# Will this change to a Trainium2 kernel pass its check?

The kernel runs 3 model parts in a row (gemma270, modernb, openelm) on the 8 cores of one Trainium2 chip. It is written with Tile and Bass and kept as a source tree under src/, which a build step joins into one file. The check builds it, runs it in the instruction-level simulator with the race detector on, and compares the outputs with a reference. The source before the change passes.

## The change

~~~diff
--- a/src/openelm/plan.py
+++ b/src/openelm/plan.py
@@ -55,8 +55,8 @@
         self.vals = past(k, "v_past")
         def rows(n, width):
             return plan("e_w" + n, [P, CH, width], groups(ins["openelm_w_" + n][:, :], EACH), view=grouped(EACH))
+        self.o = plan("e_wo", [P, QT, D], blocks(ins["openelm_w_o"][:, :]))
         self.q, self.k, self.v = rows("q", 768), rows("k", 192), rows("v", 192)
-        self.o = plan("e_wo", [P, QT, D], blocks(ins["openelm_w_o"][:, :]))
         self.gate, self.up = rows("gate", HIDDEN), rows("up", HIDDEN)
         down = ins["openelm_w_down"]
         self.down = plan("e_wdown", [P, HT - 1, D], blocks(down[: P * (HT - 1), :]))
--- a/src/schedule.py
+++ b/src/schedule.py
@@ -180,6 +180,7 @@
     store_y0(k)
     m_mlp.gate(k, w)
     k.stream.free(w.gate, w.up)
+    k.stream.send(2)
     m_mlp.down(k, w)
     k.stream.free(w.down)
 def store_y0(k):
@@ -201,7 +202,8 @@
     e_qkv.values(k, w)
     e_attn.score(k)
     e_attn.soft(k)
-    nc.sync.dma_start(k.outs[1][:, :], k.m.y1[:, :, :].rearrange("r p f -> (r p) f"))
+    for r in range(8):
+        nc.sync.dma_start(k.outs[1][64 * r : 64 * r + 64, :], k.m.y1[r, :, :])
     e_attn.mix(k, w)
     e_out.project(k, w)
     k.x.gather("every", (pl.every[:], pl.send[:], "R p f -> S p R f", {}))
~~~

## Review

The change reorders the plan of e_wo before q, k and v, adds a stream.send(2) after the gate's free, and splits the y1 store in eight. This listing asks which lines of src/ name the stream and where its class may lie.

~~~text
$ grep -rnE 'stream|class .*Stream' src
src/modernb/plan.py:3:from src.common.stream import blocks, grouped, groups, packed
src/modernb/plan.py:45:            return k.stream.plan("m_w" + name, [P, rows // P, cols], split(k.ins["modernb_w_" + name][:, :]))
src/modernb/plan.py:49:        self.down = k.stream.plan("m_wdown", [P, HT, D], groups(k.ins["modernb_w_down"][:, :], EACH), view=grouped(EACH))
src/schedule.py:6:from src.common.stream import Stream
src/schedule.py:16:        self.stream = Stream(self)
src/schedule.py:44:    k.stream.send(3)
src/schedule.py:84:    k.stream.free(w.k, w.v, w.q)
src/schedule.py:85:    k.stream.send(behind=[pl.keys[l][B], pl.vals[l][B]])
src/schedule.py:90:    k.stream.free(w.o)
src/schedule.py:91:    k.stream.send()
src/schedule.py:104:    k.stream.free(w.gate, w.up)
src/schedule.py:105:    k.stream.send(1 if l == 0 else 2)
src/schedule.py:113:    k.stream.free(w.down)
src/schedule.py:157:    k.stream.send(behind=[k.m.own, k.m.halo])
src/schedule.py:169:    k.stream.free(w.k, w.q, w.v)
src/schedule.py:170:    k.stream.send()
src/schedule.py:178:    k.stream.free(w.o)
src/schedule.py:179:    k.stream.send()
src/schedule.py:182:    k.stream.free(w.gate, w.up)
src/schedule.py:184:    k.stream.free(w.down)
src/schedule.py:197:    k.stream.send(behind=[pl.last])
src/gemma/plan.py:3:from src.common.stream import grouped, groups, packed
src/gemma/plan.py:66:            return k.stream.plan(f"g{layer}_{name}", shape, groups(src, each), view=grouped(each)) if each else k.stream.plan(f"g{layer}_{name}", shape, packed(src))
src/common/stream.py:10:class Stream:
src/common/stream.py:13:        self.sems = [k.tc.alloc_semaphore(f"stream{i}") for i in range(RING)]
src/common/stream.py:36:        with self.k.tc.tile_critical(name=f"stream{self.sent}", done=table):
src/openelm/plan.py:3:from src.common.stream import blocks, grouped, groups
src/openelm/plan.py:51:    return k.stream.plan("e_" + name, [P, PAIRS, KT * 64], src, rows=ROWS)
src/openelm/plan.py:54:        ins, plan = k.ins, k.stream.plan
~~~

The listing showed the class at src/common/stream.py line 10 and the sends and frees in src/schedule.py. This read asks how plan, send and free choose slots, semaphores and order, and what an argument of 2 does.

~~~text
$ cat -n src/common/stream.py | sed -n '1,80p'
1	from src.common.arena import BF16
2	RING, PIECE, WINDOW = 8, 5 * 1024, 3
3	class Load:
4	    def __init__(self, tensor, dst, src, span):
5	        self.tensor, self.dst, self.src, self.span = tensor, dst, src, span
6	    def pieces(self):
7	        count = self.dst.shape[1]
8	        step = max(1, PIECE * count // (self.span.stop - self.span.start))
9	        return [slice(i, min(i + step, count)) for i in range(0, count, step)]
10	class Stream:
11	    def __init__(self, k):
12	        self.k, self.shelf, self.loads, self.sent, self.piece, self.live = k, k.arena.shelf["ring"], [], 0, 0, {}
13	        self.sems = [k.tc.alloc_semaphore(f"stream{i}") for i in range(RING)]
14	    def plan(self, name, shape, src, rows=None, view=None):
15	        size = 2
16	        for n in shape[1:]:
17	            size *= n
18	        if self.shelf.at + size > self.shelf.end:
19	            self.shelf.reopen()
20	        first = self.shelf.at
21	        tensor = self.shelf.put(name, shape, BF16)
22	        self.loads.append(Load(tensor, view(tensor[:]) if view else tensor[:rows], src, range(first, self.shelf.at)))
23	        return tensor
24	    def ready(self, most):
25	        out = []
26	        for load in self.loads[self.sent : self.sent + (most or len(self.loads))]:
27	            if any(load.span.start < other.stop and other.start < load.span.stop for other in self.live.values()):
28	                break
29	            self.live[load.tensor.name] = load.span
30	            out.append(load)
31	        return out
32	    def send(self, most=None, behind=()):
33	        nc, loads, table, under_way = self.k.nc, self.ready(most), {}, []
34	        if not loads:
35	            return
36	        with self.k.tc.tile_critical(name=f"stream{self.sent}", done=table):
37	            if behind:
38	                nc.sync.keepalive_nop([nc.sync.lower_ap(t[:]) for t in behind])
39	            for load in loads:
40	                for piece in load.pieces():
41	                    if len(under_way) >= WINDOW:
42	                        nc.sync.wait_ge(*under_way[-WINDOW])
43	                    sem = self.sems[self.piece % RING]
44	                    under_way.append((sem, 16 * sum(sem is other for other, _ in under_way) + 16))
45	                    nc.sync.dma_start(load.dst[:, piece], load.src[:, piece]).then_inc(sem, 16)
46	                    table[under_way[-1]] = [load.tensor[:]]
47	                    self.piece += 1
48	                self.sent += 1
49	            table[under_way[-1]].extend(t[:] for t in behind)
50	    def free(self, *tensors):
51	        for tensor in tensors:
52	            del self.live[tensor.name]
53	def packed(matrix, rows=128):
54	    return matrix.rearrange("(p c) n -> p c n", p=rows)
55	def blocks(matrix, rows=128):
56	    return matrix.rearrange("(c p) n -> p c n", p=rows)
57	def groups(matrix, each, rows=128):
58	    return matrix.rearrange("(c p e) n -> p c e n", p=rows, e=each)
59	def grouped(each):
60	    return lambda t: t.rearrange("p (c e) n -> p c e n", e=each)
~~~

The first listing showed k.stream.plan in src/openelm/plan.py, called at line 51 and bound to a local name at line 54. This read asks what is planned there, in which order, and with which shapes and rows.

~~~text
$ cat -n src/openelm/plan.py | sed -n '1,80p'
1	from src.common.arena import F32, P
2	from src.common.gains import Gains
3	from src.common.stream import blocks, grouped, groups
4	from src.openelm.config import ALL, CH, COLS, D, EACH, HIDDEN, HT, KT, KV, NT, OWN, PAIRS, QT, ROWS, SENT
5	class Plan:
6	    def __init__(self, k):
7	        wire, work, side, const = (k.arena.shelf[n].put for n in ("wire", "work", "side", "const"))
8	        self.raw = side("e_raw", [ALL, 512], F32)
9	        self.pick = const("e_pick", [ALL, OWN])
10	        self.tail = const("e_tail", [1, P + KT * COLS])
11	        self.angles = side("e_angles", [2, 4, 32])
12	        self.turn = const("e_turn", [P, 2], F32)
13	        self.norm = Gains(k, "e_norm", ["openelm_g_a"], D, EACH, 0.0, D**0.5, "cache")
14	        self.norm2 = Gains(k, "e_norm2", ["openelm_g_m"], D, EACH, 0.0, D**0.5, "cache")
15	        self.qnorm = Gains(k, "e_qnorm", ["openelm_g_qn"], P, 1, 0.0, 8.0 * 0.125, "cache")
16	        self.knorm = Gains(k, "e_knorm", ["openelm_g_kn"], P, 1, 0.0, 8.0, "cache")
17	        k.arena.shelf["cache"].reopen()
18	        self.keys = k.arena.shelf["cache"].put("e_keys", [P, PAIRS, KT // 2, P])
19	        self.q2 = side("e_q2", [P, OWN, KV, 2, 4])
20	        self.last = wire("e_last", [ALL, 768])
21	        k.arena.shelf["work"].reopen()
22	        self.x = work("e_x", [P, CH, OWN], F32)
23	        self.sq = work("e_sq", [P, CH, OWN])
24	        self.rs = work("e_rs", [P, OWN], F32)
25	        self.xr = work("e_xr", [P, CH, OWN], F32)
26	        self.h = work("e_h", [P, CH, OWN])
27	        self.qk, self.qksq, self.q = (work("e_" + n, [P, NT, OWN]) for n in ("qk", "qksq", "q"))
28	        self.rqk, self.qt, self.qu = (work("e_" + n, [P, NT, OWN], F32) for n in ("rqk", "qt", "qu"))
29	        self.vt = work("e_vt", [P, 2, OWN])
30	        self.v = work("e_v", [OWN, KV, 2, 64])
31	        self.top = work("e_top", [ROWS + 1, COLS])
32	        self.m = work("e_m", [COLS, 1], F32)
33	        self.diag = work("e_diag", [COLS, COLS])
34	        self.low = work("e_low", [ROWS + 1, COLS], F32)
35	        self.soft = work("e_soft", [ROWS + 1, PAIRS, KT, 4], F32)
36	        self.p = work("e_p", [ROWS + 1, PAIRS, KT, 4])
37	        self.inv = work("e_inv", [P, COLS], F32)
38	        self.head = work("e_head", [P, OWN, KV, 4])
39	        self.mix = work("e_mix", [P, QT, OWN])
40	        self.x1 = work("e_x1", [P, CH, OWN], F32)
41	        self.send = work("e_send", [P, SENT], F32)
42	        self.every = wire("e_every", [P, 8, SENT], F32)
43	        self.gate = work("e_gate", [P, HT, ALL])
44	        self.hid = side("e_hid", [P, HT, ALL])
45	        self.part = work("e_part", [P, CH * ALL])
46	        self.parts = wire("e_parts", [P, 8, CH * ALL])
47	        self.y = work("e_y", [P, CH, ALL])
48	        self.rows = work("e_rows", [ALL, D])
49	def past(k, name):
50	    src = k.ins["openelm_" + name][:, :, :, :].rearrange("b k (p t) d -> p (b k) (t d)", p=ROWS)
51	    return k.stream.plan("e_" + name, [P, PAIRS, KT * 64], src, rows=ROWS)
52	class Weights:
53	    def __init__(self, k):
54	        ins, plan = k.ins, k.stream.plan
55	        self.vals = past(k, "v_past")
56	        def rows(n, width):
57	            return plan("e_w" + n, [P, CH, width], groups(ins["openelm_w_" + n][:, :], EACH), view=grouped(EACH))
58	        self.q, self.k, self.v = rows("q", 768), rows("k", 192), rows("v", 192)
59	        self.o = plan("e_wo", [P, QT, D], blocks(ins["openelm_w_o"][:, :]))
60	        self.gate, self.up = rows("gate", HIDDEN), rows("up", HIDDEN)
61	        down = ins["openelm_w_down"]
62	        self.down = plan("e_wdown", [P, HT - 1, D], blocks(down[: P * (HT - 1), :]))
63	        self.down2 = plan("e_wdown2", [P, 1, D], blocks(down[HIDDEN - P :, :]))
~~~

A send takes the next loads in plan order, up to its count if one is given, and stops at the first whose span overlaps a live one; lines 52 to 63 of src/openelm/plan.py fix the order of values, q, k, v, wo. Hazards: changed ring offsets, a send blocked by live spans, y1 store order. Where is the ring placed and what else lies on it?

~~~text
$ grep -rnE 'ring|kpast|reopen|Weights\(|\bRING\b' src
src/modernb/plan.py:7:        k.arena.shelf["work"].reopen()
src/schedule.py:20:        self.gw = [plan.Weights(self, l) for l in range(2)]
src/schedule.py:21:        self.m, self.mw = m_plan.Plan(self), m_plan.Weights(self)
src/schedule.py:22:        self.kpast = e_plan.past(self, "k_past")
src/schedule.py:23:        self.e, self.ew = e_plan.Plan(self), e_plan.Weights(self)
src/schedule.py:195:        cache.transpose(k, k.kpast, i)
src/common/arena.py:11:    "ring": (108 * 1024, 99 * 1024 + 512),
src/common/arena.py:19:    def reopen(self):
src/common/stream.py:2:RING, PIECE, WINDOW = 8, 5 * 1024, 3
src/common/stream.py:12:        self.k, self.shelf, self.loads, self.sent, self.piece, self.live = k, k.arena.shelf["ring"], [], 0, 0, {}
src/common/stream.py:13:        self.sems = [k.tc.alloc_semaphore(f"stream{i}") for i in range(RING)]
src/common/stream.py:19:            self.shelf.reopen()
src/common/stream.py:43:                    sem = self.sems[self.piece % RING]
src/openelm/plan.py:17:        k.arena.shelf["cache"].reopen()
src/openelm/plan.py:21:        k.arena.shelf["work"].reopen()
src/build.py:6:module's names by string (globals(), getattr on a module), assignments to another module's names.
~~~

The ring shelf stands at line 11 of src/common/arena.py, at 108 * 1024 with 99 * 1024 + 512, and src/common/stream.py line 19 reopens it. What do put and reopen do with at and end, and what shelves border the ring?

~~~text
$ cat -n src/common/arena.py | sed -n '1,60p'
1	from concourse import mybir
2	F32, BF16 = mybir.dt.float32, mybir.dt.bfloat16
3	WIDTH = {F32: 4, BF16: 2}
4	P = 128
5	MAP = {
6	    "const": (0, 4 * 1024),
7	    "wire": (4 * 1024, 32 * 1024),
8	    "work": (36 * 1024, 44 * 1024),
9	    "side": (80 * 1024, 18 * 1024),
10	    "cache": (98 * 1024, 10 * 1024),
11	    "ring": (108 * 1024, 99 * 1024 + 512),
12	}
13	PSUM = (2, 2, 1, 1, 1, 1)
14	class Shelf:
15	    def __init__(self, arena, name):
16	        self.arena, self.name = arena, name
17	        first, size = MAP[name]
18	        self.first, self.at, self.end = arena.base + first, arena.base + first, arena.base + first + size
19	    def reopen(self):
20	        self.at = self.first
21	    def put(self, name, shape, dtype=BF16):
22	        size = WIDTH[dtype]
23	        for n in shape[1:]:
24	            size *= n
25	        here = self.at
26	        self.at = here + (size + 31) // 32 * 32
27	        assert self.at <= self.end, f"shelf {self.name} is full at {name}: {self.at - self.end} bytes over"
28	        return self.arena.at(name, shape, dtype, here)
29	class Arena:
30	    def __init__(self, nc):
31	        self.nc = nc
32	        total = max(first + size for first, size in MAP.values())
33	        self.base = (nc.sbuf_base + 63) // 64 * 64
34	        nc.alloc_sbuf_tensor("slab", [P, self.base - nc.sbuf_base + total], mybir.dt.uint8)
35	        self.shelf = {name: Shelf(self, name) for name in MAP}
36	        self.bank = []
37	        for size in PSUM:
38	            tensor = nc.alloc_psum_tensor(f"psum{len(self.bank)}", [P, 512 * size], F32)
39	            self.bank += [Bank(tensor, i) for i in range(size)]
40	    def at(self, name, shape, dtype, offset):
41	        return self.nc.alloc_sbuf_tensor_at(name, list(shape), dtype, offset=offset)
42	class Bank:
43	    def __init__(self, psum, i):
44	        self.psum, self.first = psum, 512 * i
45	    def __getitem__(self, _):
46	        return self.psum[:]
47	def wide(bank, dims, at=0):
48	    return cut(bank.psum[:, bank.first + at :], dims)
49	def half(bank, dims):
50	    return cut(bank.psum[:, bank.first : bank.first + 512].bitcast(BF16), dims)
51	def cut(ap, dims):
52	    size = 1
53	    for n in dims:
54	        size *= n
55	    ap = ap[:, :size]
56	    if len(dims) == 1:
57	        return ap
58	    names = "abcde"[: len(dims)]
59	    return ap.rearrange(f"p ({' '.join(names)}) -> p {' '.join(names)}", **dict(zip(names, dims)))
~~~

Lines 19 to 28 of src/common/arena.py showed that put places a tensor at the running offset with 32-byte rounding and no overlap test; cache borders the ring at 108 * 1024. What sizes do the config constants give the ring tensors?

~~~text
$ grep -rnE = src/openelm/config.py
1:D, CH, EACH = 1536, 12, 4
2:OWN, ALL = 3, 24
3:QT, KV = 6, 3
4:NT = QT + 2
5:ROWS, KT = 120, 8
6:PAIRS = OWN * KV
7:COLS = PAIRS * 4
8:HIDDEN, HT = 448, 4
9:SENT = CH * OWN // 2 + CH * OWN
10:EPS = 1e-6
11:CACHE = (4, 6, 0, 2)
12:ENTER = (0, 1)
13:QKV, VALS, SUMS, TURNED, SWAPPED = 2, 3, 4, 5, 6
14:SCORE, TOP, SPREAD, TOTAL, MIX, BOTH = 0, 1, 2, 3, 4, 5
15:OUT, NORM = 7, 6
16:GATE, DOWN, SUM, FINAL = (0, 1), 2, 3, (4, 5)
~~~

The same lines left the sizes of modernb's ring tensors open. What does src/modernb/plan.py plan on the ring, and in which order?

~~~text
$ cat -n src/modernb/plan.py | sed -n '1,60p'
1	from src.common.arena import BF16, F32, P
2	from src.common.gains import Gains
3	from src.common.stream import blocks, grouped, groups, packed
4	from src.modernb.config import ALL, CH, D, EACH, HALO, HT, OWN, PAIRS, RUNS
5	class Plan:
6	    def __init__(self, k):
7	        k.arena.shelf["work"].reopen()
8	        work, side, const, wire = (k.arena.shelf[n].put for n in ("work", "side", "const", "wire"))
9	        self.odd = side("m_odd", [P, 5, 80])
10	        self.hand = side("m_hand", [80, D])
11	        self.own, self.halo = wire("m_own", [OWN, D]), wire("m_halo", [HALO, D])
12	        self.raw = {OWN: self.own, HALO: self.halo}
13	        self.turns = {OWN: side("m_turns_own", [OWN, 2, P]), HALO: side("m_turns_halo", [HALO, 2, P])}
14	        self.cos, self.sin = side("m_cos", [P, ALL]), side("m_sin", [P, ALL])
15	        self.q = side("m_q", [P, PAIRS, P])
16	        self.band = const("m_band", [P, ALL])
17	        self.places = side("m_places", [P, 2 * ALL + 1], F32)
18	        self.norm = Gains(k, "m_norm", ["modernb_g_a"], D, CH, 0.0, 1.0, "cache")
19	        self.norm2 = Gains(k, "m_norm2", ["modernb_g_m"], D, CH, 0.0, D**0.5, "cache")
20	        self.stat = {OWN: work("m_stat_own", [OWN, 16], F32), HALO: work("m_stat_halo", [HALO, 16], F32)}
21	        self.flat = {OWN: work("m_flat_own", [OWN, D]), HALO: work("m_flat_halo", [HALO, D])}
22	        self.x = work("m_x", [P, CH, OWN], F32)
23	        self.h = work("m_h", [P, CH, ALL])
24	        self.kb, self.kt, self.ku = (work("m_" + n, [P, PAIRS, ALL]) for n in ("kb", "kt", "ku"))
25	        self.k = work("m_k", [P, PAIRS, ALL])
26	        self.qb, self.qt, self.qu = (work("m_" + n, [P, PAIRS, OWN]) for n in ("qb", "qt", "qu"))
27	        self.v = [work(f"m_v{i}", [P, D]) for i in range(2)]
28	        self.p = [work(f"m_p{i}", [P, 2, ALL]) for i in range(RUNS)]
29	        self.pt = [work(f"m_pt{i}", [P, PAIRS, P]) for i in range(2)]
30	        self.diag = [work(f"m_diag{i}", [P, 2, P]) for i in range(RUNS)]
31	        self.soft = [work(f"m_soft{i}", [P, 4, 2], F32) for i in range(RUNS)]
32	        self.mix = work("m_mix", [P, PAIRS, OWN])
33	        self.xb = work("m_xb", [P, CH, OWN])
34	        self.c, self.sq = work("m_c", [P, CH, OWN], F32), work("m_sq", [P, CH, OWN])
35	        self.cg, self.rs = work("m_cg", [P, CH, OWN], F32), work("m_rs", [P, OWN], F32)
36	        self.h2 = work("m_h2", [P, CH, OWN])
37	        self.gel = [work(f"m_gel{i}", [P, 3, OWN]) for i in range(2)]
38	        self.hid = work("m_hid", [P, HT, OWN])
39	        self.y = work("m_y", [P, CH, OWN])
40	        self.rows = work("m_rows", [OWN, D])
41	        self.y1 = k.nc.dram_tensor("y1_all", [8, OWN, D], BF16)
42	class Weights:
43	    def __init__(self, k):
44	        def plan(name, rows, cols, split=packed):
45	            return k.stream.plan("m_w" + name, [P, rows // P, cols], split(k.ins["modernb_w_" + name][:, :]))
46	        self.k, self.q, self.v = (plan(n, D, D) for n in "kqv")
47	        self.o = plan("o", D, D, blocks)
48	        self.gate, self.up = plan("gate", D, 1152), plan("up", D, 1152)
49	        self.down = k.stream.plan("m_wdown", [P, HT, D], groups(k.ins["modernb_w_down"][:, :], EACH), view=grouped(EACH))
~~~

The ring's running offset also depends on the loads of gemma, which src/schedule.py line 20 plans first. What does src/gemma/plan.py plan on the ring, with which shapes?

~~~text
$ cat -n src/gemma/plan.py | sed -n '1,80p'
1	from src.common.arena import BF16, F32, P
2	from src.common.gains import Gains
3	from src.common.stream import grouped, groups, packed
4	from src.gemma.config import CH, D, EACH, GROUPS, HALVES, HEADS, HT
5	class Tokens:
6	    def __init__(self, k, g):
7	        self.g, self.n = g, g.n
8	    def early(self, work):
9	        n, s = self.n, "_" + self.g.name
10	        self.turns = work("g_turns" + s, [n, 2, P])
11	        self.cos = work("g_cos" + s, [P, n])
12	        self.sin = work("g_sin" + s, [P, 2, n])
13	        self.kg = work("g_kg" + s, [P, HALVES, n])
14	        self.ksq = work("g_ksq" + s, [P, HALVES, n])
15	        self.kt = work("g_kt" + s, [P, HALVES, n], F32)
16	        self.ku = work("g_ku" + s, [P, HALVES, n], F32)
17	        self.rk = work("g_rk" + s, [P, n], F32)
18	        self.ks = work("g_ks" + s, [P, HALVES, n])
19	        self.vs = work("g_vs" + s, [n, 256])
20	        self.q = work("g_q" + s, [P, HALVES, n // 32, HEADS, 32])
21	        self.rq = work("g_rq" + s, [P, n // 32], F32)
22	        self.mix = work("g_mix" + s, [P, HALVES, HEADS, n])
23	    def late(self, shelf):
24	        work, n, s = shelf.put, self.n, "_" + self.g.name
25	        self.sq = work("g_sq" + s, [P, CH, n])
26	        self.rs = work("g_rs" + s, [P, n], F32)
27	        self.y = work("g_y" + s, [P, CH, n], F32)
28	        self.h = work("g_h" + s, [P, CH, n])
29	        self.x = work("g_x" + s, [P, CH, n], F32)
30	        self.rows = shelf.arena.shelf["side"].put("g_rows" + s, [n, D])
31	        back = shelf.at
32	        self.qg = work("g_qg" + s, [P, HALVES, HEADS, n])
33	        self.qsq = work("g_qsq" + s, [P, HALVES, n // 32, HEADS, 32])
34	        self.qt = work("g_qt" + s, [P, HALVES, HEADS, n])
35	        self.qu = work("g_qu" + s, [P, HALVES, HEADS, n])
36	        end, shelf.at = shelf.at, back
37	        self.gel = [work(f"g_gel{i}" + s, [P, HT // self.g.turns, n]) for i in range(2)]
38	        self.hid = work("g_hid" + s, [P, HT, n])
39	        assert shelf.at <= end
40	        shelf.at = end
41	class Plan:
42	    def __init__(self, k):
43	        work, wire, const = (k.arena.shelf[n].put for n in ("work", "wire", "const"))
44	        self.tok = {g: Tokens(k, g) for g in GROUPS}
45	        self.p = [work(f"g_p{i}", [P, 1280]) for i in range(2)]
46	        self.pt = [work(f"g_pt{i}", [P, 10, P]) for i in range(2)]
47	        self.diag = [work(f"g_diag{i}", [P, P]) for i in range(2)]
48	        self.stat = [work(f"g_stat{i}", [P, 16], F32) for i in range(2)]
49	        for t in self.tok.values():
50	            t.early(work)
51	        for t in self.tok.values():
52	            t.late(k.arena.shelf["work"])
53	        self.keys = [{g: wire(f"g_keys{l}_{g.name}", [P, 8, HALVES, g.n]) for g in GROUPS} for l in range(2)]
54	        self.vals = [{g: wire(f"g_vals{l}_{g.name}", [P, g.n // 16, 256]) for g in GROUPS} for l in range(2)]
55	        self.y0 = k.nc.dram_tensor("y0_all", [8, 160, D], BF16)
56	        self.causal = const("g_causal", [P, 256])
57	        self.places = k.arena.shelf["side"].put("g_places", [P, 257], F32)
58	        self.norm = Gains(k, "g_norm", ["gemma270_g_" + n for n in ("a", "a2", "m", "m2")], D, CH, 1.0, D**0.5)
59	        self.qnorm = Gains(k, "g_qnorm", ["gemma270_g_qn"], 256, 1, 0.0, 16.0 * 0.0625)
60	        self.knorm = Gains(k, "g_knorm", ["gemma270_g_kn"], 256, 1, 0.0, 16.0)
61	class Weights:
62	    def __init__(self, k, layer):
63	        def plan(name, rows, cols, each=None):
64	            src = k.ins["gemma270_w_" + name][layer, :, :]
65	            shape = [P, rows // P, cols]
66	            return k.stream.plan(f"g{layer}_{name}", shape, groups(src, each), view=grouped(each)) if each else k.stream.plan(f"g{layer}_{name}", shape, packed(src))
67	        self.k, self.v, self.q = plan("k", D, 256), plan("v", D, 256), plan("q", D, 1024)
68	        self.o = plan("o", 1024, D, HALVES)
69	        self.gate, self.up, self.down = plan("gate", D, 2048), plan("up", D, 2048), plan("down", 2048, D, EACH)
~~~

The four files gave the shapes and plan order; frees name modernb and gemma weights, and kpast occurs at src/schedule.py lines 22 and 195 alone. Candidate hazard: shifted e_wdown2 may overlap the still live e_k_past. What values do D, CH, HT and EACH take?

~~~text
$ grep -rnE '^[A-Z].*\b(D|CH|HT|EACH|HALVES|GROUPS|OWN|HALO|ALL|P)\b.* = ' src
src/modernb/config.py:1:D, CH = 768, 6
src/modernb/config.py:3:HT, EACH = 9, 3
src/modernb/config.py:5:OWN, HALO = 64, 128
src/gemma/config.py:1:D, CH = 640, 5
src/gemma/config.py:2:HEADS, HALVES = 4, 2
src/openelm/config.py:1:D, CH, EACH = 1536, 12, 4
src/openelm/config.py:2:OWN, ALL = 3, 24
src/openelm/config.py:8:HIDDEN, HT = 448, 4
~~~

The reads so far showed the e_wdown2 plan at src/openelm/plan.py line 63, and not its users. Which lines read w.down2, w.down, w.vals and w.o, and does any line touch live or free outside the stream file?

~~~text
$ grep -rnE 'down2|w\.vals|\.live|w\.o\b|w\.(q|k|v|down|gate|up)\b' src
src/modernb/mlp.py:17:            for bank, wt in zip(own, (w.gate, w.up)):
src/modernb/mlp.py:21:                if wt is w.gate:
src/modernb/mlp.py:30:        s.ends(pe=[w.gate, w.up, pl.h2, *banks], act=[banks[0], banks[2], *pl.gel], dve=[banks[1], banks[3], *pl.gel, pl.hid])
src/modernb/mlp.py:38:                mm = nc.tensor.matmul(y[:, m, :], w.down[:, i, m::CH], pl.hid[:, i, :], start=i == 0, stop=i == HT - 1)
src/modernb/mlp.py:45:        s.ends(pe=[w.down, pl.hid, pl.y, c.eye, by, br], dve=[pl.x, pl.y, pl.rows, by, br])
src/modernb/qkv.py:17:                    mm = nc.tensor.matmul(pk[:, j, :], w.k[:, ch, at : at + 128], pl.h[:, ch, :], start=ch == 0, stop=ch == CH - 1)
src/modernb/qkv.py:29:        s.ends(pe=[w.k, pl.h, pl.kb, k.turn64, *raw, *rot], act=[pl.kb, *raw], pool=[pl.kb, pl.kt, pl.cos], dve=[pl.kt, pl.ku, pl.k, pl.sin, *rot])
src/modernb/qkv.py:37:                mm = nc.tensor.matmul(pq[:, i, :], w.q[:, ch, 128 * i : 128 * i + 128], pl.h[:, ch, HALO:], start=ch == 0, stop=ch == CH - 1)
src/modernb/qkv.py:49:        s.ends(pe=[w.q, pl.h, pl.qb, k.turn64, raw, rot], act=[pl.qb, raw], dve=[pl.qb, pl.qt, pl.qu, pl.q, pl.cos, pl.sin, rot])
src/modernb/qkv.py:57:                mm = nc.tensor.matmul(pv, pl.h[:, ch, 64 * tile : 64 * tile + 128], w.v[:, ch, 384 * i : 384 * i + 384], start=ch == 0, stop=ch == CH - 1)
src/modernb/qkv.py:60:        s.ends(pe=[w.v, pl.h, *banks], act=[v, *banks])
src/modernb/out.py:14:                mm = nc.tensor.matmul(y[:, m, :], w.o[:, i, m::CH], pl.mix[:, i, :], start=i == 0, stop=i == PAIRS - 1)
src/modernb/out.py:27:            pe=[w.o, pl.mix, pl.xb, pl.sq, c.ones, by, bm, bs],
src/schedule.py:84:    k.stream.free(w.k, w.v, w.q)
src/schedule.py:90:    k.stream.free(w.o)
src/schedule.py:104:    k.stream.free(w.gate, w.up)
src/schedule.py:113:    k.stream.free(w.down)
src/schedule.py:169:    k.stream.free(w.k, w.q, w.v)
src/schedule.py:178:    k.stream.free(w.o)
src/schedule.py:182:    k.stream.free(w.gate, w.up)
src/schedule.py:184:    k.stream.free(w.down)
src/gemma/proj.py:7:    pairs = [(w.o[:, 2 * h + e, :], t.mix[:, e, h, :]) for h in range(HEADS) for e in range(HALVES)]
src/gemma/proj.py:8:    project(k, f"g{l}_out_{t.g.name}", t, OUT[t.g], pairs, [w.o, t.mix], range(CH))
src/gemma/proj.py:10:    pairs = [(w.down[:, i, :], t.hid[:, i, :]) for i in range(HT)]
src/gemma/proj.py:11:    project(k, f"g{l}_down_{t.g.name}{chunks[0]}", t, DOWN[t.g], pairs, [w.down, t.hid], chunks)
src/gemma/query.py:17:                    mm = nc.tensor.matmul(pq[:, h, :], w.q[:, ch, at : at + 128], t.h[:, ch, :], start=ch == 0, stop=ch == CH - 1)
src/gemma/query.py:31:            pe=[w.q, t.h, *banks],
src/gemma/kv.py:15:                mm = nc.tensor.matmul(pk[:, e, :], w.k[:, ch, 128 * e : 128 * e + 128], t.h[:, ch, :], start=ch == 0, stop=ch == CH - 1)
src/gemma/kv.py:18:            mm = nc.tensor.matmul(pv, t.h[:, ch, :], w.v[:, ch, :], start=ch == 0, stop=ch == CH - 1)
src/gemma/kv.py:38:            pe=[w.k, w.v, t.h, t.ksq, c.ones, bk, bv, bs],
src/gemma/gate.py:11:        for bank, wt in zip(banks, (w.gate, w.up)):
src/gemma/gate.py:18:        s.ends(pe=[w.gate, w.up, t.h, *banks])
src/common/stream.py:12:        self.k, self.shelf, self.loads, self.sent, self.piece, self.live = k, k.arena.shelf["ring"], [], 0, 0, {}
src/common/stream.py:27:            if any(load.span.start < other.stop and other.start < load.span.stop for other in self.live.values()):
src/common/stream.py:29:            self.live[load.tensor.name] = load.span
src/common/stream.py:52:            del self.live[tensor.name]
src/openelm/mlp.py:15:        for dst, wt in ((pg, w.gate), (pu, w.up)):
src/openelm/mlp.py:20:            if wt is w.gate:
src/openelm/mlp.py:27:        s.ends(pe=[w.gate, w.up, pl.every, *banks], act=[pl.gate, banks[0]], dve=[pl.gate, pl.hid, banks[1]])
src/openelm/mlp.py:34:                wt = (w.down[:, i] if i < HT - 1 else w.down2[:, 0])[:, columns(m, EACH)]
(50 lines in all)
~~~

Line 34 of src/openelm/mlp.py reads w.down2 as the last chunk, without testing that it was sent, and frees name w tensors alone, so e_k_past stays live once sent. No line so far showed what happens on a read of an SBUF tensor that was not written. Which lines of lib/concourse define the rule of a check on uninitialized reads?

~~~text
$ grep -rnE 'check_uninitialized|ninitialized.?[Rr]ead|uninitialized' lib/concourse
(library or docs, not printed)
~~~

The library grep pointed to lib/concourse/bass_interp_rust.pyi lines 453 to 465. What does it say of uninitialized reads, per byte or per tensor?

~~~text
$ cat -n lib/concourse/bass_interp_rust.pyi | sed -n '425,500p'
(library or docs, not printed)
~~~

The stub lib/concourse/bass_interp_rust.pyi lines 461 to 465 describe a flag, on by default: while it is on, reading bytes that are unwritten, or that another tensor wrote last, raises. Ring offsets: e_k_past 59904 to 69120 (69120 = 59904 + 9*512*2); changed e_wdown2 58368 to 61440.

## Verdict

1. The change plans e_wo before q, k, v, adds send(2) after modernb's gate, and splits the y1 store.
2. Offsets from ring start, size 101888 (arena.py 11). Gemma layer 1 wraps at q: 10240+10240+20480*3=81920. m_wk, m_wq add 9216 each to 100352; m_wv wraps; 9216*2+13824*3=59904. e_k_past is 59904-69120, values end at 78336.
3. Before: q ended at 96768, k at 101376, v wrapped; 4608+18432+10752*2+9216+3072=56832, below e_k_past.
4. Now wo ends at 96768 and q wraps: 18432+4608*2+10752*2+9216=58368, so e_wdown2 is 58368-61440 and overlaps e_k_past by 1536 bytes.
5. e_k_past goes out earlier in plan order, and no stream.free in src/ names it. ready() (stream.py 26-28) therefore breaks at e_wdown2 in schedule.py 197's send, the last one; it is never loaded.
6. openelm/mlp.py 34 still reads w.down2. By bass_interp_rust.pyi 461-465, with the flag on as by default, reading bytes that another tensor wrote last raises.
7. send(2) finds k, v at 18432-27648, free once m_wgate is freed. The y1 slices cover the same 512 rows; their queue effect is open, of low weight.
8. Heaviest risk: step 5, a bad read.

Forecast: bad read.

## The check

~~~text
tile_stack_gemma270_modernb_openelm.py: 37 modules, 1747 lines
E   concourse.bass_interp.WorkerFailure: Worker process crashed during simulation: 1 (exit code 1), 2 (exit code 1), 3 (exit code 1), 4 (exit code 1), 5 (exit code 1), 6 (exit code 1), 7 (exit code 1), 8 (exit code 1)
E   Worker 1 raised RuntimeError: Attempt to read data for sbuf tensor timed_kernel/e_wdown2_310 (id: 221) accessed memory that's potentially conflicting with
E     - timed_kernel/m_wdown_253 (debug: Some(OpDebugInfo(OpDebugInfoData { op_name: None, tensorizer_id: None, filename: Some("tile_stack_gemma270_modernb_openelm.py"), lineno: Some(44), bass_funcname: Some("common_arena__Arena.at"), kernel_name: Some("test_tile_stack_gemma270_modernb_openelm:timed_kernel"), 
E    [len(self.mem_ids) = 221]
E   caused by RuntimeError: in instruction I-4963: OpDebugInfo(OpDebugInfoData { op_name: None, tensorizer_id: None, filename: Some("tile_stack_gemma270_modernb_openelm.py"), lineno: Some(1311), bass_funcname: Some("openelm_mlp__down"), kernel_name: Some("test_tile_stack_gemma270_modernb_openelm:timed_kernel"), 
E   (The other workers' errors are in this exception's `raised`, and on stderr.)
1 failed
~~~

## Finding the cause

The run named e_wdown2 read in openelm_mlp__down on bytes that m_wdown had last written, matching an unsent load. Is each read of the past keys, in cache.transpose, declared in its section so a later load on those bytes waits?

~~~text
$ grep -rnE 'def transpose|past|ends\(|Section\(' src/openelm/cache.py
8:    with Section(k, "e_small") as s:
19:        s.ends(load=[pl.raw, pl.angles, *(g.raw for g in (pl.norm, pl.norm2, pl.qnorm, pl.knorm))])
22:    with Section(k, "e_constants") as s:
28:        s.ends(pool=[pl.raw, pl.pick, pl.tail, pl.q2, pl.hid, pl.keys])
31:    with Section(k, "e_angles") as s:
35:        s.ends(pe=[pl.angles, k.c.eye, bank], dve=[pl.turn, bank])
36:def transpose(k, past, i):
38:    with Section(k, f"e_cache{i}") as s:
41:            mm = nc.tensor.transpose(flat[:, t, :], past[:ROWS, i, 128 * t : 128 * t + 128], k.c.ident(ROWS))
49:        s.ends(pe=[past, k.c.eye, bank], **{"dve" if i % 2 else "act": [pl.keys, bank]})
~~~

Lines 36 to 49 of src/openelm/cache.py showed that transpose reads the past keys on the tensor queue and lists past under pe in its section, which likely orders a later write on those bytes behind it. Does releasing kpast after the ninth transpose let e_wdown2 load?

The message names a read of e_wdown2 in openelm_mlp__down on bytes last written through m_wdown. With e_wo planned before q, k and v in src/openelm/plan.py, q no longer fits behind it and wraps, and e_wdown2 moves from 53760-56832 to 58368-61440. That span overlaps m_wdown (46080-59904), which src/schedule.py line 184 frees, and e_k_past (59904-69120), which no line frees. Stream.ready at src/common/stream.py lines 26 to 28 breaks on the live e_k_past span in the last send, so e_wdown2 is never loaded; its first 1536 bytes still hold m_wdown. The past keys are dead after the nine transposes, so their span can be freed before that send.

~~~diff
--- a/src/schedule.py
+++ b/src/schedule.py
@@ -194,6 +194,7 @@
     k.x.scatter("last", (pl.last[:], k.m.rows[40:, :], "R (S b) f -> S (b R) f", {"b": 3}))
     for i in range(9):
         cache.transpose(k, k.kpast, i)
+    k.stream.free(k.kpast)
     k.x.gather("y1", (k.m.y1[:, :, :], k.m.rows[:], "R p f -> S R p f", {}))
     k.stream.send(behind=[pl.last])
     e_qkv.enter(k)
~~~

The last send likely includes e_wdown2, its write waits for the transposes through Tile's ordering of aliases, and e_down reads its own bytes. The check likely passes, with the early wo order, the send of two loads and the split y1 store all kept.

~~~text
tile_stack_gemma270_modernb_openelm.py: 37 modules, 1748 lines
Relative error of output 0 in the simulator: 5.856e-03
Relative error of output 1 in the simulator: 6.640e-03
Relative error of output 2 in the simulator: 7.022e-03
1 passed
~~~

## Why

In the changed src/openelm/plan.py, e_wo is planned before q, k and v, so q no longer fits behind it and wraps to the start of the ring. By the offsets, e_wdown2 moves to 58368-61440, across the start of e_k_past at 59904, which no line of src/ freed. Stream.ready in src/common/stream.py stops at a load whose span meets a live one, so the last send left e_wdown2 out. The run failed in openelm_mlp__down, reading e_wdown2 on bytes potentially conflicting with m_wdown; with k.stream.free(k.kpast) alone added, the check passed. No run tried the plan order apart from send(2) and the split y1 store, but the passing version keeps all three. Here, e_wdown2 was read soundly where its span met no live load at the last send, and failed where it met e_k_past, still live.

Read before the verdict: src/common/stream.py:1-80, src/openelm/plan.py:1-80, src/common/arena.py:1-60, src/modernb/plan.py:1-60, src/gemma/plan.py:1-80, lib/concourse/bass_interp_rust.pyi:425-500.
